# Will this change to a Trainium2 kernel pass its check?

The kernel runs 3 model parts in a row (lintf, moonenc, read2) on the 8 cores of one Trainium2 chip. It is written with Tile and Bass and kept as a source tree under src/, which a build step joins into one file. The check builds it, runs it in the instruction-level simulator with the race detector on, and compares the outputs with a reference. The source before the change passes.

## The change

~~~diff
--- a/src/common/stream.py
+++ b/src/common/stream.py
@@ -1,9 +1,18 @@
 from src.common.core import whole
 RING = 16
+VECTORS = 5
 class Stream:
     def __init__(self, k):
         self.k = k
         self.ring = [k.tc.alloc_semaphore(f"load{r}") for r in range(RING)]
+        self.own = [k.tc.alloc_semaphore(f"vector{r}") for r in range(VECTORS)]
+    def vectors(self, name, loads):
+        k, done = self.k, {}
+        with k.tc.tile_critical(name=name, done=done):
+            for n, (tensor, dst, src) in enumerate(loads):
+                k.nc.gpsimd.dma_start(out=dst, in_=src).then_inc(self.own[n], 16)
+                done[(self.own[n], 16)] = [tensor]
+            whole(done)
     def run(self, name, first, loads, pace=0, queues=1):
         k, done = self.k, {}
         with k.tc.tile_critical(name=name, done=done):
--- /dev/null
+++ b/src/common/warm.py
@@ -0,0 +1,14 @@
+from src.common.core import whole
+def inline(k, bank, count):
+    ident = k.const.ident
+    wide = ident[:].rearrange("p (o n) -> p o n", o=1).to_broadcast([128, 4, 128])
+    for _ in range(count):
+        put = k.nc.tensor.matmul(k.banks[bank][:].rearrange("p (o n) -> p o n", o=4), ident[:], wide, start=True, stop=True)
+    return put
+def run(k, bank, count):
+    done = {}
+    with k.tc.tile_critical(name="warm", done=done):
+        inline(k, bank, count).then_inc(k.e0, 1)
+        done[(k.e0, 1)] = [k.const.ident, k.banks[bank]]
+        whole(done)
+
--- a/src/lintf/attend.py
+++ b/src/lintf/attend.py
@@ -38,8 +38,8 @@
 def scalar(k, t):
     for i in range(6):
         norm1.evacuate(k, t, i)
-        if i in (2, 3):
-            for n in (0, 1) if i == 2 else (2, 3):
+        if i in (1, 2):
+            for n in (0, 1) if i == 1 else (2, 3):
                 fold.weights(k, t, n)
     qkv.scalar(k, t)
     for n in range(6, 12):
@@ -49,7 +49,7 @@
 def vector(k, t):
     for i in range(7):
         norm1.stats(k, t, i)
-        if i == 4:
+        if i == 5:
             for n in range(4, 8):
                 fold.weights(k, t, n)
             fold.biases(k, t)
--- a/src/lintf/finish.py
+++ b/src/lintf/finish.py
@@ -1,23 +1,28 @@
 from src.common.core import Alu, whole
 from src.lintf.config import OWN
-def run(k, t, x):
-    nc, done, c, b = k.nc, {}, k.const, k.banks
+def half(k, t, c, done):
+    nc, cols = k.nc, slice(512 * c, 512 * c + 512)
+    out = k.banks[c][:OWN, :]
+    nc.tensor.matmul(out, k.const.ones[:1, :OWN], k.const.b_mdown[:, cols], start=True, stop=False)
+    for r in range(8):
+        put = nc.tensor.matmul(out, k.const.ident[:OWN, :OWN], t.part[:, r, cols], start=False, stop=r == 7)
+    put.then_inc(k.mm, 1)
+    nc.vector.wait_ge(k.mm, 1)
+    nc.vector.tensor_tensor(t.y0[c][:], out, t.res[:, cols], op=Alu.add).then_inc(k.mm_d, 1)
+    done[(k.mm, 1)] = [t.part, k.const.ones, k.const.b_mdown, k.const.ident, k.banks[c]]
+    done[(k.mm_d, 1)] = [t.y0[c], t.res, k.banks[c]]
+def first(k, t, x):
+    done = {}
     with k.tc.tile_critical(name="lintf_finish", done=done):
-        for half in range(2):
-            cols = slice(512 * half, 512 * half + 512)
-            out = b[half][:OWN, :]
-            nc.tensor.matmul(out, c.ones[:1, :OWN], c.b_mdown[:, cols], start=True, stop=False)
-            for r in range(8):
-                put = nc.tensor.matmul(out, c.ident[:OWN, :OWN], t.part[:, r, cols], start=False, stop=r == 7)
-            put.then_inc(k.mm, 1)
-            if half == 0:
-                nc.tensor.nop().then_inc(k.pace, 1)
-            nc.vector.wait_ge(k.mm, half + 1)
-            nc.vector.tensor_tensor(t.y0[:, cols], out, t.res[:, cols], op=Alu.add).then_inc(k.mm_d, 1)
-        nc.vector.drain()
-        nc.vector.tensor_copy(x[:], t.y0[:, :416]).then_inc(k.e0, 1)
-        done[(k.mm, 2)] = [t.part, c.ones, c.b_mdown, c.ident, b[0], b[1]]
-        done[(k.mm_d, 2)] = [t.y0, t.res, b[0], b[1]]
-        done[(k.e0, 1)] = [t.y0, x]
+        half(k, t, 0, done)
+        k.nc.tensor.nop().then_inc(k.pace, 1)
+        k.nc.vector.drain()
+        k.nc.vector.tensor_copy(x[:], t.y0[0][:, :416]).then_inc(k.e0, 1)
+        done[(k.e0, 1)] = [t.y0[0], x]
+        whole(done)
+def second(k, t):
+    done = {}
+    with k.tc.tile_critical(name="lintf_rest", done=done):
+        half(k, t, 1, done)
         whole(done)
 
--- a/src/lintf/layer.py
+++ b/src/lintf/layer.py
@@ -21,13 +21,17 @@
             gain += exchange.scatter(cc, 0, t.part[16 * i:16 * i + 16], t.yp[i][:], "R (S a) n -> S a R n")
         exchange.arrived(cc, 0, gain, t.part)
 def finish(k, t, x):
-    last.run(k, t, x)
+    last.first(k, t, x)
+def rest(k, t):
+    last.second(k, t)
 def give(k, t):
-    every = k.nc.dram_tensor("y0_rows", [8, 96, 1024], BF)
+    every = k.nc.dram_tensor("y0_rows", [8, 96, 2, 512], BF)
     with exchange.open_(k, 1, every) as cc:
-        gain = exchange.gather(cc, 0, every[:], t.y0[:], "R p n -> S R p n")
+        gain = 0
+        for c in range(2):
+            gain += exchange.gather(cc, 0, every[:, :, c, :], t.y0[c][:], "R p n -> S R p n")
         exchange.arrived(cc, 0, gain, every)
-    return every
+    return every.rearrange("r p c n -> r p (c n)")
 def store(k, every, out):
     exchange.store_rows(k, every, out)
 
--- a/src/lintf/outproj.py
+++ b/src/lintf/outproj.py
@@ -1,4 +1,4 @@
-from src.common import constants, flips, norms
+from src.common import constants, flips, norms, warm
 from src.common.core import Alu, whole
 from src.lintf.config import EPS, KT, OWN
 FLIP_BANKS = (2, 3)
@@ -47,13 +47,14 @@
         multiply(k, t)
         residual(k, t)
         normalize(k, t)
+        warm.inline(k, 4, 10)
         flip(k, t)
         keep(k, t)
         norms.finish(k, done, 1, t.res)
         done[(k.mm, 2)] = [t.mixA, t.w_o, c.ones, c.b_o, b[0], b[1]]
         done[(k.mm_d, 2)] = [t.xr, t.res, b[0], b[1]]
         done[(k.e0, 1)] = [t.res, t.h2, k.norm.root, k.norm.shift]
-        done[(k.flip, 2)] = [t.h2, c.ident, b[2], b[3]]
+        done[(k.flip, 2)] = [t.h2, c.ident, b[2], b[3], b[4]]
         done[(k.flip_a, 1)] = [t.h2T[0], c.late_f, b[2]]
         done[(k.flip_d, 1)] = [t.h2T[1], c.late_f, b[3]]
         whole(done)
--- a/src/lintf/plan.py
+++ b/src/lintf/plan.py
@@ -24,13 +24,14 @@
         ("mix", "live", 13856, (128, 6, 128), BF),
         ("mixT", "live", 15392, (128, 8, 6, 16), BF),
         ("mixA", "live", 16928, (128, 8, 96), BF),
-        ("res", "live", 18464, (96, 1024), F32),
-        *((f"h2T{c}", "live", 22560 + 768 * c, (128, 4, 96), BF) for c in range(2)),
-        ("xr", "live", 24096, (96, 1024), BF),
-        ("h2", "live", 26144, (96, 1024), BF),
-        ("y0", "flip", 16384, (96, 1024), BF),
+        ("res", "live", 26272, (96, 1024), F32),
+        *((f"h2T{c}", "live", 24224 + 768 * c, (128, 4, 96), BF) for c in range(2)),
+        ("xr", "live", 20128, (96, 1024), BF),
+        ("h2", "live", 22176, (96, 1024), BF),
+        *((f"y0_{c}", "flip", 16384 + 1024 * c, (96, 512), BF) for c in range(2)),
     ])
     t.x = [getattr(t, f"x{i}") for i in range(6)]
+    t.y0 = [t.y0_0, t.y0_1]
     t.h2A, t.h2T = [t.h2A0, t.h2A1], [t.h2T0, t.h2T1]
     t.yp = [getattr(t, f"yp{i}") for i in range(6)]
     return t
--- a/src/moonenc/attend.py
+++ b/src/moonenc/attend.py
@@ -47,7 +47,7 @@
         outproj.run(k, t, l)
         mlp.run(k, t, l)
         norms.finish(k, done, 1, t.x)
-        done[(k.flip, 4)] = [t.h, t.mix, c.ident, b[5], b[7]]
+        done[(k.flip, 4)] = [t.h, t.mix, c.ident, b[5], b[6], b[7]]
         done[(k.flip_a, 2)] = [t.mT, t.hT, c.late_f, b[7]]
         done[(k.flip_d, 2)] = [t.mT, t.hT, c.late_f, b[5]]
         done[(k.mm, 1)] = [t.mT, weight(t, "w_o", l)]
--- a/src/moonenc/enter.py
+++ b/src/moonenc/enter.py
@@ -1,7 +1,7 @@
 from src.common import flips, norms
 from src.common.core import Alu, whole
 from src.moonenc import norm
-from src.moonenc.config import HEAD, HEADS, KP, KT, OWN, TURN, WIDTH
+from src.moonenc.config import AUG, HEAD, HEADS, KP, KT, OWN, PAD, TURN, WIDTH
 from src.moonenc.plan import weight
 ORDER = "kvq"
 FLIP_BANKS = (3, 4)
@@ -32,16 +32,29 @@
     hd = (t.hd_k, t.hd_q)[n]
     k.nc.tensor.wait_ge(k.top, n + 1)
     k.nc.tensor.wait_ge(k.exp, n + 1)
+    if n:
+        k.nc.tensor.wait_ge(k.e0, 1)
     blocks = [hd[:, 2 * p:2 * p + 2, :].rearrange("p h e -> p (h e)") for p in range(4)]
     flips.flip(k, FLIP_BANKS[n], blocks, OWN).then_inc(k.flip, 1)
-def keep(k, t, n):
-    src = k.half(FLIP_BANKS[n])[:, :4 * OWN].rearrange("p (k t) -> p k t", k=4)
-    k.nc.scalar.wait_ge(k.flip, 3 + n)
-    flips.copy_out(k.nc.scalar, (t.kT, t.qT)[n][:], src).then_inc(k.flip_a, 1)
+def keep_keys(k, t):
+    src = k.half(FLIP_BANKS[0])[:, :4 * OWN].rearrange("p (k t) -> p k t", k=4)
+    k.nc.scalar.wait_ge(k.flip, 3)
+    flips.copy_out(k.nc.scalar, t.kT[:], src).then_inc(k.flip_a, 1)
+def keep_queries(k, t):
+    for u, (engine, event) in enumerate(((k.nc.scalar, k.flip_a), (k.nc.vector, k.flip_d))):
+        rows = slice(PAD * u, PAD * u + PAD)
+        src = k.half(FLIP_BANKS[1])[rows, :4 * OWN].rearrange("p (k t) -> p k t", k=4)
+        engine.wait_ge(k.flip, 4)
+        flips.copy_out(engine, t.qT[rows, u::2, :], src).then_inc(event, 1)
+def clear(k, t):
+    k.nc.gpsimd.memset(t.hd_q[:, :, HEAD:AUG], 0.0).then_inc(k.e0, 1)
+    k.nc.gpsimd.wait_ge(k.mm, 3)
+    k.nc.gpsimd.memset(t.qM[:], 0.0).then_inc(k.e1, 1)
 def run(k, t, l):
     nc, done, c, b = k.nc, {}, k.const, k.banks
     with k.tc.tile_critical(name=f"moon_enter{l}", done=done):
         norm.run(k, t, "moonenc_g_a", l, 0, 0, 0)
+        clear(k, t)
         norm.ready(k, 0, 0)
         for n in range(3):
             project(k, t, l, n)
@@ -50,17 +63,20 @@
         flip(k, t, 0)
         nc.scalar.wait_ge(k.mm, 2)
         nc.scalar.copy(t.v[:, :, :HEAD], b[1][:OWN, :WIDTH].rearrange("p (h e) -> p h e", h=HEADS)).then_inc(k.val_a, 1)
-        keep(k, t, 0)
+        keep_keys(k, t)
         turn(k, t, 1)
         rest(k, t, 1)
         flip(k, t, 1)
-        keep(k, t, 1)
+        keep_queries(k, t)
         norms.finish(k, done, 1, t.x)
-        done[(k.flip, 4)] = [t.h, t.hd_k, t.hd_q, c.ident, b[3], b[4], b[5], b[7]]
+        done[(k.flip, 4)] = [t.h, t.hd_k, t.hd_q, c.ident, b[3], b[4], b[5], b[6], b[7]]
         done[(k.flip_a, 1)] = [b[7]]
         done[(k.flip_a, 2)] = [t.kT, b[3]]
         done[(k.flip_a, 3)] = [t.hT, c.late_f, t.qT, b[4]]
-        done[(k.flip_d, 1)] = [t.hT, c.late_f, b[5]]
+        done[(k.flip_d, 1)] = [b[5]]
+        done[(k.flip_d, 2)] = [t.hT, c.late_f, t.qT, b[4]]
+        done[(k.e0, 1)] = [t.hd_q]
+        done[(k.e1, 1)] = [t.qM]
         done[(k.mm, 3)] = [t.hT, *(weight(t, "w_" + n, l) for n in "qkv"), b[0], b[1], b[2]]
         done[(k.low, 2)] = [t.tab, b[0], b[2]]
         done[(k.top, 2)] = [t.turn, t.hd_k, t.hd_q]
--- a/src/moonenc/norm.py
+++ b/src/moonenc/norm.py
@@ -1,5 +1,6 @@
-from src.common import constants, flips, norms
+from src.common import constants, flips, norms, warm
 from src.moonenc.config import EPS, KP, KT, OWN
+WARM = 8
 BANKS = (7, 5)
 def run(k, t, gain, l, flipped, left_a, left_d):
     nc = k.nc
@@ -7,6 +8,7 @@
     norms.stats(k, 0, t.x[:], OWN, EPS)
     norms.shift(k, 0, OWN)
     norms.scale(k, 0, t.h[:], t.x[:], OWN)
+    warm.inline(k, 6, WARM)
     nc.tensor.wait_ge(k.scaled, 1)
     for g in range(2):
         nc.tensor.wait_ge((k.flip_a, k.flip_d)[g], (left_a, left_d)[g])
--- a/src/moonenc/plan.py
+++ b/src/moonenc/plan.py
@@ -21,11 +21,11 @@
         ("mx", "live", 13280, (96, 8, 2), F32),
         ("inv", "live", 13344, (96, 8), F32),
         ("kT", "live", 13376, (128, 4, 96), BF),
-        ("qT", "live", 14144, (128, 4, 96), BF),
-        ("qM", "live", 14912, (128, 4, 96), BF),
+        ("qT", "live", 14144, (128, 8, 96), BF),
         ("v", "live", 15680, (96, 8, 53), BF),
         ("h", "live", 16544, (96, 416), BF),
-        ("hT", "live", 17376, (128, 4, 96), BF),
+        ("hT", "live", 17696, (128, 4, 96), BF),
+        ("qM", "live", 16544, (128, 8, 96), BF),
         ("x", "live", 18464, (96, 416), F32),
         ("mix", "live", 26272, (96, 416), BF),
         ("mT", "live", 27104, (KP, 4, 96), BF),
--- a/src/moonenc/prepare.py
+++ b/src/moonenc/prepare.py
@@ -8,13 +8,14 @@
                 put = nc.gpsimd.tensor_copy(t.tab[:, j, :, e], t.raw[:, j, :])
         put.then_inc(k.e0, 1)
         nc.gpsimd.memset(t.hd_q[:], 0.0)
+        nc.gpsimd.memset(t.qT[:], 0.0)
         nc.gpsimd.memset(t.hd_k[:], 0.0)
-        nc.gpsimd.memset(t.v[:], 1.0)
-        nc.gpsimd.memset(t.hT[96:, 3, :], 1.0).then_inc(k.e1, 1)
+        nc.gpsimd.memset(t.v[:], 1.0).then_inc(k.e1, 1)
         nc.gpsimd.wait_ge(k.e1, 1)
+        nc.gpsimd.memset(t.hT[96:, 3, :], 1.0)
         nc.gpsimd.memset(t.hd_k[:, :, HEAD:HEAD + 1], 1.0).then_inc(k.e1, 1)
         done[(k.e0, 1)] = [t.tab, t.raw]
-        done[(k.e1, 2)] = [t.hd_q, t.hd_k, t.v, t.hT]
+        done[(k.e1, 2)] = [t.hd_q, t.qT, t.hd_k, t.v, t.hT]
         whole(done)
 assert KP >= 96
 
--- a/src/moonenc/scores.py
+++ b/src/moonenc/scores.py
@@ -3,11 +3,10 @@
 from src.moonenc.config import HEAD, OWN, PAD
 def multiply(k, t, n):
     p, u, half = n // 4, n % 2, n // 2 % 2
-    rows = slice(PAD * u, PAD * u + HEAD)
     if n >= 3:
         k.nc.tensor.wait_ge(k.score_d, n - 2)
     out = k.banks[n % 3][:OWN, :384].rearrange("p (r t) -> p r t", r=4)
-    k.nc.tensor.matmul(out, t.qT[rows, p, :], t.kA[rows, 4 * half:4 * half + 4, p, :], start=True, stop=True).then_inc(k.score, 1)
+    k.nc.tensor.matmul(out, t.qT[:, 2 * p + u, :], t.kA[:, 4 * half:4 * half + 4, p, :], start=True, stop=True).then_inc(k.score, 1)
     if n == 8:
         k.nc.tensor.nop().then_inc(k.pace, 1)
 def maximum(k, t, n):
@@ -25,5 +24,8 @@
     flips.flip(k, 7, [t.hd_q[:, 2 * p:2 * p + 2, :].rearrange("p h e -> p (h e)")], OWN).then_inc(k.flip, 1)
 def keep(k, t, p):
     k.nc.scalar.wait_ge(k.flip, p + 1)
-    flips.copy_out(k.nc.scalar, t.qM[:, p, :], k.half(7)[:, :OWN]).then_inc(k.flip_a, 1)
+    for u in range(2):
+        rows = slice(PAD * u, PAD * u + PAD)
+        put = flips.copy_out(k.nc.scalar, t.qM[rows, 2 * p + u, :], k.half(7)[rows, :OWN])
+    put.then_inc(k.flip_a, 1)
 
--- a/src/moonenc/weigh.py
+++ b/src/moonenc/weigh.py
@@ -1,18 +1,17 @@
 from src.common.core import Act, Alu
-from src.moonenc.config import AUG, HEAD, HEADS, OWN, PAD, SCALE
+from src.moonenc.config import AUG, HEAD, HEADS, OWN, SCALE
 def order(k, t, p):
     src = t.kA[:, :, p, :].rearrange("p r (i a) -> p i r a", i=6)
     k.nc.gpsimd.tensor_copy(t.kB[:, p].rearrange("p i (r a) -> p i r a", r=8), src).then_inc(k.e0, 1)
 def multiply(k, t, n):
     p, u, half = n // 4, n % 2, n // 2 % 2
-    rows = slice(PAD * u, PAD * u + AUG)
     k.nc.tensor.wait_ge(k.flip_a, p + 1)
     k.nc.tensor.wait_ge(k.e0, p + 1)
     if n >= 3:
         k.nc.tensor.wait_ge(k.exp, n - 2)
     for j in range(3):
         i = 3 * half + j
-        put = k.nc.tensor.matmul(k.banks[3 + n % 3][:, OWN * j:OWN * j + OWN], t.kB[rows, p, i, :], t.qM[rows, p, :],
+        put = k.nc.tensor.matmul(k.banks[3 + n % 3][:, OWN * j:OWN * j + OWN], t.kB[:, p, i, :], t.qM[:, 2 * p + u, :],
                                  start=True, stop=True)
     put.then_inc(k.mm, 1)
 def exp(k, t, n):
--- a/src/schedule.py
+++ b/src/schedule.py
@@ -1,4 +1,4 @@
-from src.common import constants, core, norms, stream
+from src.common import constants, core, norms, stream, warm
 from src.lintf import layer as lintf
 from src.lintf import plan as lintf_plan
 from src.moonenc import layer as moonenc
@@ -17,8 +17,8 @@
 def program(k, lt, mt, rt, ins, outs):
     weights = stream.Stream(k)
     tables = read2_plan.table_loads(rt, ins)
-    first = lintf_plan.first_loads(lt, ins) + constants.early_loads(k.const, ins)
-    n = weights.run("load_first", 0, first, queues=2)
+    weights.vectors("load_vectors", constants.early_loads(k.const, ins))
+    n = weights.run("load_first", 0, lintf_plan.first_loads(lt, ins), queues=2)
     pid = k.nc.sync.partition_id()
     norms.prepare(k)
     constants.prepare(k)
@@ -26,34 +26,39 @@
     small = lintf_plan.own_loads(lt, ins, pid) + constants.late_loads(k.const, ins) + moonenc_plan.angle_loads(mt, ins, pid)
     n = weights.run("load_small", n, small)
     lintf.attend_and_share(k, lt)
+    warm.run(k, 3, 14)
     constants.turn_late(k)
     lintf.project_and_share(k, lt)
+    warm.run(k, 4, 20)
     n = weights.run("load_moon0", n, moonenc_plan.mlp_loads(mt, ins, 0), pace=1)
     n = weights.run("load_table2", n, tables[2:4], pace=2)
     lintf.expand_and_share(k, lt)
     table.run(k, rt, 2)
+    moonenc_prepare.run(k, mt)
     lintf.finish(k, lt, mt.x)
     n = weights.run("load_table4", n, tables[4:], pace=3)
-    moonenc_prepare.run(k, mt)
     moonenc.enter_and_share(k, mt, 0)
+    lintf.rest(k, lt)
     table.run(k, rt, 3)
+    table.run(k, rt, 4)
     moonenc.attend(k, mt, 0)
     every = lintf.give(k, lt)
     moonenc.tail(k, mt, 0)
     n = weights.run("load_moon1", n, moonenc_plan.mlp_loads(mt, ins, 1) + tables[:2] + moonenc_plan.qkvo_loads(mt, ins, 1), pace=4)
     moonenc.enter_and_share(k, mt, 1)
-    table.run(k, rt, 4)
+    table.run(k, rt, 5)
+    table.run(k, rt, 0)
     moonenc.attend(k, mt, 1)
     moonenc.tail(k, mt, 1)
     n = weights.run("load_read", n, read2_plan.mlp_loads(rt, ins), pace=5)
     lintf.store(k, every, outs[0])
     moonenc.round_rows(k, mt)
     read2.enter_and_share(k, rt, mt.y1)
-    table.run(k, rt, 5)
+    table.run(k, rt, 1)
     read2.gate_and_share(k, rt)
-    table.run(k, rt, 0)
+    warm.run(k, 4, 8)
     read2.norm_and_share(k, rt)
-    table.run(k, rt, 1)
+    warm.run(k, 4, 12)
     every = moonenc.give(k, mt)
     read2.read_and_share(k, rt)
     moonenc.store(k, every, outs[1])
~~~

## Review

The change moves tiles in two plans, adds warm-up matmuls, splits the finish step and reorders table steps. src/moonenc/plan.py holds the second set of tile places. Which offsets and sizes does it give kT, qT, qM, v, h, hT, x and the weights?

~~~text
$ cat -n src/moonenc/plan.py | sed -n '1,57p'
1	import concourse.bass as bass
2	from src.common.core import BF, F32
3	from src.moonenc.config import KP
4	def place(k):
5	    rows = [(f"w_{n}{l}", "moon", 3328 * j, (KP, 4, 416), BF) for j, n in enumerate("qkvo") for l in range(2)]
6	    for l in range(2):
7	        at = 13312 + 24960 * l
8	        rows += [
9	            (f"w_up{l}", "moon", at, (KP + 1, 4, 1664), BF),
10	            (f"w_dn{l}", "moon", at + 13312, (128, 13, 416), BF),
11	            (f"b_dn{l}", "moon", at + 24128, (1, 416), BF),
12	        ]
13	    return k.arena.place_all("moon", rows + [
14	        ("kA", "live", 0, (128, 8, 4, 96), BF),
15	        ("vA", "live", 6144, (128, 6, 8, 53), BF),
16	        ("hd_k", "live", 11232, (96, 8, 64), BF),
17	        ("hd_q", "live", 12256, (96, 8, 64), BF),
18	        ("turn", "live", 20128, (96, 4, 8, 16, 2), F32),
19	        ("kB", "live", 20128, (128, 4, 6, 128), BF),
20	        ("gT", "live", 20128, (128, 13, 96), BF),
21	        ("mx", "live", 13280, (96, 8, 2), F32),
22	        ("inv", "live", 13344, (96, 8), F32),
23	        ("kT", "live", 13376, (128, 4, 96), BF),
24	        ("qT", "live", 14144, (128, 4, 96), BF),
25	        ("qM", "live", 14912, (128, 4, 96), BF),
26	        ("v", "live", 15680, (96, 8, 53), BF),
27	        ("h", "live", 16544, (96, 416), BF),
28	        ("hT", "live", 17376, (128, 4, 96), BF),
29	        ("x", "live", 18464, (96, 416), F32),
30	        ("mix", "live", 26272, (96, 416), BF),
31	        ("mT", "live", 27104, (KP, 4, 96), BF),
32	        ("pT", "live", 27872, (128, 4, 3, 96), BF),
33	        ("tab", "live", 30528, (96, 2, 16, 2), F32),
34	        ("raw", "live", 30784, (96, 2, 16), BF),
35	        ("y1", "live", 16544, (96, 416), BF),
36	    ])
37	def weight(t, name, l):
38	    return getattr(t, f"{name}{l}")
39	def loads(t, ins, l):
40	    return qkvo_loads(t, ins, l) + mlp_loads(t, ins, l)
41	def qkvo_loads(t, ins, l):
42	    out = []
43	    for n in "kvqo":
44	        w = weight(t, f"w_{n}", l)
45	        out.append((w, w[:], ins[f"moonenc_w_{n}"][l].rearrange("(p k) n -> p k n", p=KP)))
46	    return out
47	def mlp_loads(t, ins, l):
48	    up, dn, bd = (weight(t, n, l) for n in ("w_up", "w_dn", "b_dn"))
49	    return [
50	        (up, up[:KP], ins["moonenc_w_up"][l].rearrange("(p k) n -> p k n", p=KP)),
51	        (up, up[KP:, 3, :], ins["moonenc_b_up"][l].rearrange("(o n) -> o n", o=1)),
52	        (dn, dn[:], ins["moonenc_w_down"][l].rearrange("(k p) n -> p k n", p=128)),
53	        (bd, bd[:], ins["moonenc_b_down"][l].rearrange("(o n) -> o n", o=1)),
54	    ]
55	def angle_loads(t, ins, pid):
56	    return [(t.raw, t.raw[16 * i:16 * i + 16, j, :], ins[n][bass.ds(pid * 16 + 128 * i, 16), :])
57	            for j, n in enumerate(("moonenc_cos", "moonenc_sin")) for i in range(6)]
~~~

The plan places its tiles through k.arena. How does src/common/arena.py turn an area name and an offset into memory, and does it check or order overlapping tiles?

~~~text
$ cat -n src/common/arena.py | sed -n '1,33p'
1	from concourse import mybir
2	BF, F32 = mybir.dt.bfloat16, mybir.dt.float32
3	SIZE = {BF: 2, F32: 4}
4	REGIONS = {
5	    "const": (0, 6400),
6	    "moon": (6400, 64512),
7	    "table": (70912, 55296),
8	    "flip": (126208, 55296),
9	    "live": (181504, 31328),
10	}
11	TOTAL = 212832
12	BANKS = 8
13	class Arena:
14	    def __init__(self, nc):
15	        self.nc, self.base, self.placed = nc, -(-nc.sbuf_base // 32) * 32, {}
16	        self.slab = nc.sbuf_tensor("slab", [128, TOTAL // 4], F32)
17	        self.slab.__enter__()
18	    def close(self):
19	        self.slab.__exit__(None, None, None)
20	    def place(self, name, region, at, shape, dtype):
21	        first, size = REGIONS[region]
22	        need = SIZE[dtype]
23	        for n in shape[1:]:
24	            need *= n
25	        assert at % 32 == 0 and at + need <= size, f"{name}: {at} + {need} bytes in {region} ({size})"
26	        assert name not in self.placed, name
27	        self.placed[name] = self.nc.alloc_sbuf_tensor_at(name, list(shape), dtype, offset=self.base + first + at)
28	        return self.placed[name]
29	    def place_all(self, prefix, rows):
30	        out = type(prefix, (), {})()
31	        for name, region, at, shape, dtype in rows:
32	            setattr(out, name, self.place(f"{prefix}_{name}", region, at, shape, dtype))
33	        return out
~~~

Places are offsets within a region, checked for alignment, size and a new name, not for overlap. Hazards: (1) qM at 16544+1536=18080 overlaps h and hT at 17696; (2) res at 26272+4096=30368 overlaps mix, mT, pT until rest; (3) prepare now precedes finish, over lintf's mix; (4) e0/e1 counts; (5) bank 6 warm-ups. How is moon_enter ordered?

~~~text
$ cat -n src/moonenc/enter.py | sed -n '1,69p'
1	from src.common import flips, norms
2	from src.common.core import Alu, whole
3	from src.moonenc import norm
4	from src.moonenc.config import HEAD, HEADS, KP, KT, OWN, TURN, WIDTH
5	from src.moonenc.plan import weight
6	ORDER = "kvq"
7	FLIP_BANKS = (3, 4)
8	def project(k, t, l, n):
9	    w = weight(t, "w_" + ORDER[n], l)
10	    for kk in range(KT):
11	        put = k.nc.tensor.matmul(k.banks[n][:OWN, :WIDTH], t.hT[:KP, kk, :], w[:, kk, :], start=kk == 0, stop=kk == KT - 1)
12	    put.then_inc(k.mm, 1)
13	def turn(k, t, n):
14	    nc, z = k.nc, k.banks[2 * n][:OWN, :WIDTH].rearrange("p (h e) -> p h e", h=HEADS)[:, :, :TURN]
15	    hd, shape = (t.hd_k, t.hd_q)[n], [OWN, HEADS, TURN]
16	    by = [t.turn[:, 2 * n + j].rearrange("p h d e -> p h (d e)") for j in range(2)]
17	    nc.vector.wait_ge(k.mm, 1 + 2 * n)
18	    for j in range(2):
19	        table = t.tab[:, j:j + 1].rearrange("p o d e -> p o (d e)").to_broadcast(shape)
20	        put = nc.vector.tensor_tensor(by[j], z, table, op=Alu.mult)
21	    put.then_inc(k.low, 1)
22	    nc.vector.drain()
23	    cos, sin = t.turn[:, 2 * n], t.turn[:, 2 * n + 1]
24	    out = hd[:, :, :TURN].rearrange("p h (d e) -> p h d e", e=2)
25	    nc.vector.tensor_tensor(out[:, :, :, 0], cos[:, :, :, 0], sin[:, :, :, 1], op=Alu.subtract)
26	    nc.vector.tensor_tensor(out[:, :, :, 1], cos[:, :, :, 1], sin[:, :, :, 0], op=Alu.add).then_inc(k.top, 1)
27	def rest(k, t, n):
28	    z = k.banks[2 * n][:OWN, :WIDTH].rearrange("p (h e) -> p h e", h=HEADS)
29	    k.nc.scalar.wait_ge(k.low, n + 1)
30	    k.nc.scalar.copy((t.hd_k, t.hd_q)[n][:, :, TURN:HEAD], z[:, :, TURN:]).then_inc(k.exp, 1)
31	def flip(k, t, n):
32	    hd = (t.hd_k, t.hd_q)[n]
33	    k.nc.tensor.wait_ge(k.top, n + 1)
34	    k.nc.tensor.wait_ge(k.exp, n + 1)
35	    blocks = [hd[:, 2 * p:2 * p + 2, :].rearrange("p h e -> p (h e)") for p in range(4)]
36	    flips.flip(k, FLIP_BANKS[n], blocks, OWN).then_inc(k.flip, 1)
37	def keep(k, t, n):
38	    src = k.half(FLIP_BANKS[n])[:, :4 * OWN].rearrange("p (k t) -> p k t", k=4)
39	    k.nc.scalar.wait_ge(k.flip, 3 + n)
40	    flips.copy_out(k.nc.scalar, (t.kT, t.qT)[n][:], src).then_inc(k.flip_a, 1)
41	def run(k, t, l):
42	    nc, done, c, b = k.nc, {}, k.const, k.banks
43	    with k.tc.tile_critical(name=f"moon_enter{l}", done=done):
44	        norm.run(k, t, "moonenc_g_a", l, 0, 0, 0)
45	        norm.ready(k, 0, 0)
46	        for n in range(3):
47	            project(k, t, l, n)
48	        turn(k, t, 0)
49	        rest(k, t, 0)
50	        flip(k, t, 0)
51	        nc.scalar.wait_ge(k.mm, 2)
52	        nc.scalar.copy(t.v[:, :, :HEAD], b[1][:OWN, :WIDTH].rearrange("p (h e) -> p h e", h=HEADS)).then_inc(k.val_a, 1)
53	        keep(k, t, 0)
54	        turn(k, t, 1)
55	        rest(k, t, 1)
56	        flip(k, t, 1)
57	        keep(k, t, 1)
58	        norms.finish(k, done, 1, t.x)
59	        done[(k.flip, 4)] = [t.h, t.hd_k, t.hd_q, c.ident, b[3], b[4], b[5], b[7]]
60	        done[(k.flip_a, 1)] = [b[7]]
61	        done[(k.flip_a, 2)] = [t.kT, b[3]]
62	        done[(k.flip_a, 3)] = [t.hT, c.late_f, t.qT, b[4]]
63	        done[(k.flip_d, 1)] = [t.hT, c.late_f, b[5]]
64	        done[(k.mm, 3)] = [t.hT, *(weight(t, "w_" + n, l) for n in "qkv"), b[0], b[1], b[2]]
65	        done[(k.low, 2)] = [t.tab, b[0], b[2]]
66	        done[(k.top, 2)] = [t.turn, t.hd_k, t.hd_q]
67	        done[(k.exp, 2)] = [t.hd_k, t.hd_q, b[0], b[2]]
68	        done[(k.val_a, 1)] = [t.v, b[1]]
69	        whole(done)
~~~

Still open is whether bank 6, which warm-ups in norm now write, is read by something unordered. Which banks and done entries does moonenc attend use, and in what engine order?

~~~text
$ cat -n src/moonenc/attend.py | sed -n '1,57p'
1	from src.common import norms
2	from src.common.core import whole
3	from src.moonenc import mlp, outproj, scores, weigh
4	from src.moonenc.plan import weight
5	def attention(k, t, l):
6	    done, b = {}, k.banks
7	    with k.tc.tile_critical(name=f"moon_attend{l}", done=done):
8	        tensor(k, t)
9	        for p in range(4):
10	            weigh.order(k, t, p)
11	        for p in range(4):
12	            for u in range(4):
13	                scores.maximum(k, t, 4 * p + u)
14	            scores.negate(k, t, p)
15	            scores.keep(k, t, p)
16	            for u in range(4):
17	                weigh.exp(k, t, 4 * p + u)
18	        weigh.divide(k, t)
19	        done[(k.score, 16)] = [t.qT, t.kA, b[0], b[1], b[2]]
20	        done[(k.score_d, 16)] = [t.mx, b[0], b[1], b[2]]
21	        done[(k.low, 4)] = [t.mx, t.hd_q]
22	        done[(k.flip, 4)] = [t.hd_q, k.const.ident, b[7]]
23	        done[(k.flip_a, 4)] = [t.qM, b[7]]
24	        done[(k.e0, 4)] = [t.kA, t.kB]
25	        done[(k.mm, 16)] = [t.kB, t.qM, b[3], b[4], b[5]]
26	        done[(k.exp, 16)] = [t.pT, b[3], b[4], b[5]]
27	        done[(k.pv, 4)] = [t.pT, t.vA, b[6]]
28	        done[(k.pv_d, 1)] = [t.mix, t.inv, b[6]]
29	        whole(done)
30	def tensor(k, t):
31	    for n in range(7):
32	        scores.multiply(k, t, n)
33	    for p in range(4):
34	        scores.flip(k, t, p)
35	        if p < 3:
36	            scores.multiply(k, t, 4 * p + 7)
37	        if p >= 1:
38	            weigh.values(k, t, p - 1)
39	        for u in range(4):
40	            weigh.multiply(k, t, 4 * p + u)
41	            if p < 2 and u < 3:
42	                scores.multiply(k, t, 4 * p + 8 + u)
43	    weigh.values(k, t, 3)
44	def tail(k, t, l):
45	    done, c, b = {}, k.const, k.banks
46	    with k.tc.tile_critical(name=f"moon_tail{l}", done=done):
47	        outproj.run(k, t, l)
48	        mlp.run(k, t, l)
49	        norms.finish(k, done, 1, t.x)
50	        done[(k.flip, 4)] = [t.h, t.mix, c.ident, b[5], b[7]]
51	        done[(k.flip_a, 2)] = [t.mT, t.hT, c.late_f, b[7]]
52	        done[(k.flip_d, 2)] = [t.mT, t.hT, c.late_f, b[5]]
53	        done[(k.mm, 1)] = [t.mT, weight(t, "w_o", l)]
54	        done[(k.mm, 5)] = [t.hT, t.gT, weight(t, "w_up", l), weight(t, "w_dn", l), weight(t, "b_dn", l), c.ones, *b[:5]]
55	        done[(k.mm_a, 3)] = [t.gT, b[1], b[2], b[3]]
56	        done[(k.mm_d, 2)] = [t.x, b[0], b[4]]
57	        whole(done)
~~~

weigh.py multiplies kB by qM and fills banks. Which banks hold the weighted values, and which increments do engines give after reading them?

~~~text
$ cat -n src/moonenc/weigh.py | sed -n '1,37p'
1	from src.common.core import Act, Alu
2	from src.moonenc.config import AUG, HEAD, HEADS, OWN, PAD, SCALE
3	def order(k, t, p):
4	    src = t.kA[:, :, p, :].rearrange("p r (i a) -> p i r a", i=6)
5	    k.nc.gpsimd.tensor_copy(t.kB[:, p].rearrange("p i (r a) -> p i r a", r=8), src).then_inc(k.e0, 1)
6	def multiply(k, t, n):
7	    p, u, half = n // 4, n % 2, n // 2 % 2
8	    rows = slice(PAD * u, PAD * u + AUG)
9	    k.nc.tensor.wait_ge(k.flip_a, p + 1)
10	    k.nc.tensor.wait_ge(k.e0, p + 1)
11	    if n >= 3:
12	        k.nc.tensor.wait_ge(k.exp, n - 2)
13	    for j in range(3):
14	        i = 3 * half + j
15	        put = k.nc.tensor.matmul(k.banks[3 + n % 3][:, OWN * j:OWN * j + OWN], t.kB[rows, p, i, :], t.qM[rows, p, :],
16	                                 start=True, stop=True)
17	    put.then_inc(k.mm, 1)
18	def exp(k, t, n):
19	    k.nc.scalar.wait_ge(k.mm, n + 1)
20	    if n >= 4:
21	        k.nc.scalar.wait_ge(k.pv, n // 4)
22	    k.nc.scalar.activation(t.pT[:, n % 4].rearrange("p i t -> p (i t)"), k.banks[3 + n % 3][:, :3 * OWN], Act.Exp, scale=SCALE).then_inc(k.exp, 1)
23	def values(k, t, p):
24	    k.nc.tensor.wait_ge(k.exp, 4 * p + 4)
25	    for u in range(2):
26	        h = 2 * p + u
27	        for i in range(6):
28	            put = k.nc.tensor.matmul(k.banks[6][:OWN, AUG * h:AUG * h + AUG], t.pT[:, u + 2 * (i // 3), i % 3, :], t.vA[:, i, h, :],
29	                                     start=i == 0, stop=i == 5)
30	    put.then_inc(k.pv, 1)
31	def divide(k, t):
32	    nc, ps = k.nc, k.banks[6][:OWN, :AUG * HEADS].rearrange("p (h e) -> p h e", h=HEADS)
33	    nc.vector.wait_ge(k.pv, 4)
34	    nc.vector.reciprocal(t.inv[:], ps[:, :, HEAD])
35	    nc.vector.drain()
36	    inv = t.inv[:].rearrange("p (h o) -> p h o", o=1).to_broadcast([OWN, HEADS, HEAD])
37	    nc.vector.tensor_tensor(t.mix[:].rearrange("p (h e) -> p h e", h=HEADS), ps[:, :, :HEAD], inv, op=Alu.mult).then_inc(k.pv_d, 1)
~~~

scores.py reads qT, writes hd_q and keeps qM. What does negate write in hd_q, since the change clears columns HEAD to AUG on Pool and later multiplies all 128 rows?

~~~text
$ cat -n src/moonenc/scores.py | sed -n '1,28p'
1	from src.common import flips
2	from src.common.core import Alu, AX
3	from src.moonenc.config import HEAD, OWN, PAD
4	def multiply(k, t, n):
5	    p, u, half = n // 4, n % 2, n // 2 % 2
6	    rows = slice(PAD * u, PAD * u + HEAD)
7	    if n >= 3:
8	        k.nc.tensor.wait_ge(k.score_d, n - 2)
9	    out = k.banks[n % 3][:OWN, :384].rearrange("p (r t) -> p r t", r=4)
10	    k.nc.tensor.matmul(out, t.qT[rows, p, :], t.kA[rows, 4 * half:4 * half + 4, p, :], start=True, stop=True).then_inc(k.score, 1)
11	    if n == 8:
12	        k.nc.tensor.nop().then_inc(k.pace, 1)
13	def maximum(k, t, n):
14	    p, u, half = n // 4, n % 2, n // 2 % 2
15	    k.nc.vector.wait_ge(k.score, n + 1)
16	    k.nc.vector.tensor_reduce(t.mx[:, 2 * p + u, half:half + 1], k.banks[n % 3][:OWN, :384], axis=AX.X, op=Alu.max).then_inc(k.score_d, 1)
17	def negate(k, t, p):
18	    k.nc.vector.drain()
19	    k.nc.vector.tensor_reduce(t.hd_q[:, 2 * p:2 * p + 2, HEAD], t.mx[:, 2 * p:2 * p + 2, :], axis=AX.X, op=Alu.max,
20	                              negate=True).then_inc(k.low, 1)
21	def flip(k, t, p):
22	    k.nc.tensor.wait_ge(k.low, p + 1)
23	    if p:
24	        k.nc.tensor.wait_ge(k.flip_a, p)
25	    flips.flip(k, 7, [t.hd_q[:, 2 * p:2 * p + 2, :].rearrange("p h e -> p (h e)")], OWN).then_inc(k.flip, 1)
26	def keep(k, t, p):
27	    k.nc.scalar.wait_ge(k.flip, p + 1)
28	    flips.copy_out(k.nc.scalar, t.qM[:, p, :], k.half(7)[:, :OWN]).then_inc(k.flip_a, 1)
~~~

norm.py gets the warm-up matmuls on bank 6. Which wait stands before the flips, and which other banks does this helper use?

~~~text
$ cat -n src/moonenc/norm.py | sed -n '1,23p'
1	from src.common import constants, flips, norms
2	from src.moonenc.config import EPS, KP, KT, OWN
3	BANKS = (7, 5)
4	def run(k, t, gain, l, flipped, left_a, left_d):
5	    nc = k.nc
6	    gains = constants.column(k, gain, 4 * l)
7	    norms.stats(k, 0, t.x[:], OWN, EPS)
8	    norms.shift(k, 0, OWN)
9	    norms.scale(k, 0, t.h[:], t.x[:], OWN)
10	    nc.tensor.wait_ge(k.scaled, 1)
11	    for g in range(2):
12	        nc.tensor.wait_ge((k.flip_a, k.flip_d)[g], (left_a, left_d)[g])
13	        blocks = [t.h[:, n::KT] for n in (2 * g, 2 * g + 1)]
14	        flips.flip(k, BANKS[g], blocks, OWN).then_inc(k.flip, 1)
15	        engine = (nc.scalar, nc.vector)[g]
16	        engine.wait_ge(k.flip, flipped + g + 1)
17	        for j in range(2):
18	            n = 2 * g + j
19	            put = flips.gain_out(engine, t.hT[:KP, n, :], k.half(BANKS[g])[:KP, j * OWN:(j + 1) * OWN], gains[:KP, n:n + 1])
20	        put.then_inc((k.flip_a, k.flip_d)[g], 1)
21	def ready(k, left_a, left_d):
22	    k.nc.tensor.wait_ge(k.flip_a, left_a + 1)
23	    k.nc.tensor.wait_ge(k.flip_d, left_d + 1)
~~~

In clear, Pool waits for mm 3, after the h flips and hT matmuls; hT ones start at 17696+3*192=18272, past qM's end 18080; bank 6 is read in attend under pv_d 1 and also warmed in enter. Still open is how critical sections order cross-block overlaps: where do the docs describe tile_critical and done?

~~~text
$ grep -rnE 'tile_critical|done=|done map|manual_schedule' docs
(library or docs, not printed)
~~~

The moonenc reads leave open whether e0 and e1, now also raised in clear, are raised or awaited in the shared norm helper. Which semaphores and waits does src/common/norms.py use?

~~~text
$ cat -n src/common/norms.py | sed -n '1,48p'
1	from src.common.core import Act, Alu, F32
2	def place(k):
3	    return k.arena.place_all("norm", [
4	        ("st", "const", 5824, (128, 6, 2, 6), F32),
5	        ("mv", "const", 6112, (128, 6, 2), F32),
6	        ("root", "const", 6176, (128, 6), F32),
7	        ("shift", "const", 6208, (128, 6), F32),
8	        ("power", "const", 6240, (128, 1), F32),
9	    ])
10	def prepare(k):
11	    k.nc.vector.memset(k.norm.power[:], -0.5)
12	def piece(k, n, c, x, rows):
13	    k.nc.vector.bn_stats(k.norm.st[:rows, n, c, :], x)
14	def gather(k, n, parts, rows, eps):
15	    nc, t = k.nc, k.norm
16	    nc.vector.drain()
17	    nc.vector.bn_aggr(t.mv[:rows, n, :], t.st[:rows, n, :parts, :])
18	    nc.vector.drain()
19	    nc.vector.tensor_scalar_add(t.root[:rows, n:n + 1], t.mv[:rows, n, 1:2], eps).then_inc(k.stat, 1)
20	    nc.gpsimd.wait_ge(k.stat, n + 1)
21	    nc.gpsimd.tensor_tensor(t.root[:rows, n:n + 1], t.root[:rows, n:n + 1], t.power[:rows, :], op=Alu.pow).then_inc(k.rsq, 1)
22	def stats(k, n, x, rows, eps):
23	    width = x.shape[-1]
24	    parts = 2 if width > 512 else 1
25	    step = width // parts
26	    for c in range(parts):
27	        piece(k, n, c, x[:, c * step:(c + 1) * step], rows)
28	    gather(k, n, parts, rows, eps)
29	def shift(k, n, rows):
30	    nc, t = k.nc, k.norm
31	    nc.vector.wait_ge(k.rsq, n + 1)
32	    nc.vector.scalar_tensor_tensor(
33	        t.shift[:rows, n:n + 1], t.mv[:rows, n, 0:1], -1.0, t.root[:rows, n:n + 1], op0=Alu.mult, op1=Alu.mult
34	    ).then_inc(k.shift, 1)
35	def scale(k, n, h, x, rows, pool=False):
36	    nc, t = k.nc, k.norm
37	    root, minus = t.root[:rows, n:n + 1], t.shift[:rows, n:n + 1]
38	    (nc.gpsimd if pool else nc.scalar).wait_ge(k.shift, n + 1)
39	    if pool:
40	        nc.gpsimd.tensor_scalar(h, x, root, minus, op0=Alu.mult, op1=Alu.add).then_inc(k.scaled, 1)
41	    else:
42	        nc.scalar.activation(h, x, Act.Identity, bias=minus, scale=root).then_inc(k.scaled, 1)
43	def finish(k, done, count, *tensors):
44	    t = k.norm
45	    done[(k.stat, count)] = [t.st, t.mv, t.root, t.power, *tensors]
46	    done[(k.rsq, count)] = [t.root, t.power]
47	    done[(k.shift, count)] = [t.mv, t.root, t.shift]
48	    done[(k.scaled, count)] = [t.root, t.shift, *tensors]
~~~

norms.py raises stat, rsq, shift, scaled and neither e0 nor e1. Still open is the count of early loads against VECTORS = 5. What does src/common/constants.py load and prepare?

~~~text
$ cat -n src/common/constants.py | sed -n '1,80p'
1	from concourse.masks import make_identity
2	from src.common.core import Alu, BF, F32
3	COLUMNS = {
4	    "lintf_b_mup": (4, 128),
5	    "read2_g_m": (5, 128), "read2_g_out": (5, 128),
6	}
7	ROWS = sum(n for n, _ in COLUMNS.values())
8	STRAIGHT = {
9	    "lintf_g_a": (8, 128), "lintf_b_a": (8, 128), "lintf_b_q": (1, 128), "lintf_b_k": (1, 128),
10	    "lintf_g_m": (8, 128), "lintf_b_m": (8, 128),
11	    "moonenc_g_a": (8, 104), "moonenc_g_m": (8, 104),
12	}
13	FIRST = 4
14	WIDE = sum(n for n, _ in STRAIGHT.values())
15	def place(k):
16	    return k.arena.place_all("const", [
17	        ("ident", "const", 0, (128, 128), BF),
18	        ("mask", "const", 256, (128, 128), BF),
19	        ("ones", "const", 512, (128, 128), BF),
20	        ("raw", "const", 768, (ROWS, 128), BF),
21	        ("cols", "const", 1024, (128, ROWS), F32),
22	        ("early", "const", 1088, (128, 18), BF),
23	        ("late", "const", 1152, (128, WIDE - 18), BF),
24	        ("early_f", "const", 1216, (128, 18), F32),
25	        ("late_f", "const", 1312, (128, WIDE - 18), F32),
26	        ("bias", "const", 1440, (128, 4), F32),
27	        ("b_v", "const", 1472, (1, 128), BF),
28	        ("b_o", "const", 1728, (1, 1024), BF),
29	        ("b_mdown", "const", 3776, (1, 1024), BF),
30	    ])
31	def column(k, name, first=0):
32	    at = 0
33	    for other, (n, _) in COLUMNS.items():
34	        if other == name:
35	            return k.const.cols[:, at + first:at + n]
36	        at += n
37	    at = 0
38	    for other, (n, _) in STRAIGHT.items():
39	        if other == name:
40	            early = at < 18
41	            return (k.const.early_f if early else k.const.late_f)[:, at - 18 * (not early) + first:at - 18 * (not early) + n]
42	        at += n
43	    raise KeyError(name)
44	def straight(ins, names, tile):
45	    loads, at = [], 0
46	    for name in names:
47	        n, p = STRAIGHT[name]
48	        src = ins[name]
49	        layers = [src[l] for l in range(src.shape[0])] if len(src.shape) == 2 else [src]
50	        each = n // len(layers)
51	        for one in layers:
52	            loads.append((tile, tile[:p, at:at + each], one.rearrange("(p k) -> p k", k=each)))
53	            at += each
54	    return loads
55	def bias_row(ins, t, row):
56	    return (getattr(t, row), getattr(t, row)[:], ins["lintf_" + row].rearrange("(o n) -> o n", o=1))
57	def early_loads(t, ins):
58	    return straight(ins, list(STRAIGHT)[:FIRST], t.early) + [bias_row(ins, t, "b_v")]
59	def late_loads(t, ins):
60	    loads, at = straight(ins, list(STRAIGHT)[FIRST:], t.late), 0
61	    for name, (n, width) in COLUMNS.items():
62	        src = ins[name]
63	        full = src.shape[0] // width
64	        loads.append((t.raw, t.raw[at:at + full, :width], src[:full * width].rearrange("(n p) -> n p", p=width)))
65	        if full < n:
66	            rest = src.shape[0] - full * width
67	            for copy in range(width // rest):
68	                loads.append((t.raw, t.raw[at + full:at + n, copy * rest:(copy + 1) * rest], src[full * width:].rearrange("(o p) -> o p", o=1)))
69	        at += n
70	    return loads + [bias_row(ins, t, row) for row in ("b_o", "b_mdown")]
71	def prepare(k):
72	    nc, t = k.nc, k.const
73	    nc.gpsimd.memset(t.ident[:], 0.0)
74	    make_identity(nc, t.ident[:], nomemset=True)
75	    nc.gpsimd.memset(t.late[:], 0.0)
76	    nc.gpsimd.memset(t.ones[:], 1.0)
77	    nc.scalar.copy(t.early_f[:], t.early[:])
78	    nc.gpsimd.memset(t.mask[:], 1.0)
79	    nc.gpsimd.affine_select(out=t.mask[:], in_=t.mask[:], compare_op=Alu.is_ge, fill=0.0, base=0,
80	                            pattern=[[1, 128]], channel_multiplier=-1)
~~~

early_loads gives four straight rows plus b_v, five if one-dimensional. The docs grep pointed to programming-models/02-tile.md from line 118 on critical sections with done. Does the entry of a section with done wait, for every engine, on placed tensors that overlap by address?

~~~text
$ cat -n docs/trainium-docs/programming-models/02-tile.md | sed -n '118,186p'
(library or docs, not printed)
~~~

Section rules with done: at a section's edges Tile orders accesses to tensors that alloc_sbuf_tensor_at placed on shared bytes under different names, listed counts start at entry, and the kernel orders the instructions of a body against each other. Every hazard worked through on printed lines closed. Does the check on the changed kernel agree?

## Verdict

1. The change moves tiles, adds warm-up matmuls, splits lintf_finish, and moves folds, prepare and table steps.
2. The risk that weighs most is qM (16544 to 18080) over h and hT (from 17696). Disjoint bytes kept them apart before. Now clear waits mm 3, behind the h flips and the hT matmuls on Tensor. The hT ones start at 17696+3*192=18272, beyond qM. At the edges of sections Tile orders accesses to tensors that alloc_sbuf_tensor_at placed on shared bytes under different names (02-tile.md line 154), so the next h write waits for qM's readers.
3. Full-row products: prepare zeroes qT, hd_q and hd_k; clear zeroes hd_q's HEAD column before flip 1 (wait e0 1) and qM. The other head's rows and the padding add zero.
4. Res (26272 to 30368) aliases mix, mT and pT; rest precedes attend, and section edges order them. Prepare over lintf's mix is ordered likewise.
5. Counts: norms.py raises neither e0 nor e1. Listed counts start at section entry. flip_d 2 is met by norm and keep_queries. early_loads gives 4+1=5 loads for 5 semaphores.
6. Bank 6 is warmed in enter and tail, and read in attend under pv_d 1.
7. Open: strided DRAM targets in give, likely accepted.

Forecast: passes.

## The check

~~~text
tile_stack_lintf_moonenc_read2.py: 42 modules, 1686 lines
Relative error of output 0 in the simulator: 3.072e-03
Relative error of output 1 in the simulator: 3.531e-03
Relative error of output 2 in the simulator: 9.107e-03
1 passed
~~~

## What the pass rests on

The check on the changed kernel passed with relative errors 3.072e-03, 3.531e-03 and 9.107e-03, so it agreed with the verdict; the pass does not show why. The qM memset lies over h and hT inside one section, where Tile adds no waits between the body's instructions. Does removing Pool's wait for mm 3 in clear alone make the check fail, and with which message?

Inside moon_enter the Pool memset of qM (bytes 16544 to 18080 of live) covers h and the start of hT (from 17696). Pool's wait for mm 3 puts it behind Tensor's flips of h and the projections from hT. The section is raw Bass, so Tile adds no wait between its instructions. Without this wait nothing orders the memset with Scalar's write of h, Tensor's reads of h, or the writes and reads of hT, and the race detector should report a data race on these bytes.

~~~diff
--- a/src/moonenc/enter.py
+++ b/src/moonenc/enter.py
@@ -48,7 +48,6 @@
         flips.copy_out(engine, t.qT[rows, u::2, :], src).then_inc(event, 1)
 def clear(k, t):
     k.nc.gpsimd.memset(t.hd_q[:, :, HEAD:AUG], 0.0).then_inc(k.e0, 1)
-    k.nc.gpsimd.wait_ge(k.mm, 3)
     k.nc.gpsimd.memset(t.qM[:], 0.0).then_inc(k.e1, 1)
 def run(k, t, l):
     nc, done, c, b = k.nc, {}, k.const, k.banks
~~~

Likely a data race: RaceCondition in moon_enter0 between Pool's memset of qM and Scalar's write or Tensor's read of h.

~~~text
tile_stack_lintf_moonenc_read2.py: 42 modules, 1685 lines
E   concourse.bass_interp.WorkerRaceCondition: Worker process crashed during simulation: 1 (exit code 1), 2 (exit code 1), 4 (exit code 1), 5 (exit code 1), 6 (exit code 1), 7 (exit code 1), 8 (exit code 1)
E   Worker 1 raised bass_rust.RaceCondition: Single-core race (core 0)
E   WRITE(timed_kernel/moon_h_178) without proper synchronization with prior op WRITE(timed_kernel/moon_qM_180) which is Pool instruction #45, but this WRITE is only synchronized with Pool instructions through #43.
E   Prior Instruction I-1395 :  PL Memset out=[dt.bfloat16@timed_kernel/moon_qM_180_set:[[768, 128], [1, 768]]] mode=Const constant=0  update:S[e1]++1 layer=timed_kernel
E   Current Instruction I-1372 : ACT Activation wait:S[DMAHOSTGEN0_88]>=48 out=[dt.bfloat16@timed_kernel/moon_h_178_set:[[416, 96], [1, 416]]] in=[dt.float32@timed_kernel/moon_x_181_set:[[416, 96], [1, 416]], dt.float32@timed_kernel/norm_shift_110_set:[[6, 96], [1, 1]], dt.float32@timed_kernel/norm_root_109_set:[[6, 96], [1, 1]], 0] func=ActivationFunctionType.Identity  update:S[scaled]++1 layer=timed_kernel
E   Prior WRITE AP: PhysicalAccessPattern(ap=[[768, 128], [1, 768]], offset=0, dtype=dt.bfloat16, dynamic_ap_info=None, memref='timed_kernel/moon_qM_180', memsetref='timed_kernel/moon_qM_180_set', shape_register=None, bass_ap=None)
E   Current WRITE AP: PhysicalAccessPattern(ap=[[416, 96], [1, 416]], offset=0, dtype=dt.bfloat16, dynamic_ap_info=None, memref='timed_kernel/moon_h_178', memsetref='timed_kernel/moon_h_178_set', shape_register=None, bass_ap=None)
E   Shadow view of prior WRITE:911
E   Shadow view of current WRITE:912
E   Prior Instruction Traceback:
E     File "test_sim_stack_lintf_moonenc_read2.py", line 1161, in test_tile_stack_lintf_moonenc_read2
E       _rtest()
E     File "test_sim_stack_lintf_moonenc_read2.py", line 867, in test_tile_stack_lintf_moonenc_read2
E       _ret = tile_stack_lintf_moonenc_read2_kernel(tc, ins, outs)
E     File "src/main.py:13, in tile_stack_lintf_moonenc_read2_kernel
E       schedule__run(tc, ins, outs)
E     File "src/schedule.py:15, in schedule__run
E       schedule__program(k, lt, mt, rt, ins, outs)
E     File "src/schedule.py:40, in schedule__program
E       moonenc_layer__enter_and_share(k, mt, 0)
E     File "src/moonenc/layer.py:7, in moonenc_layer__enter_and_share
E       moonenc_enter__run(k, t, l)
E     File "src/moonenc/enter.py:56, in moonenc_enter__run
E       moonenc_enter__clear(k, t)
E     File "src/moonenc/enter.py:51, in moonenc_enter__clear
E       k.nc.gpsimd.memset(t.qM[:], 0.0).then_inc(k.e1, 1)
E   Current Instruction Traceback:
E     File "test_sim_stack_lintf_moonenc_read2.py", line 1161, in test_tile_stack_lintf_moonenc_read2
E       _rtest()
E     File "test_sim_stack_lintf_moonenc_read2.py", line 867, in test_tile_stack_lintf_moonenc_read2
E       _ret = tile_stack_lintf_moonenc_read2_kernel(tc, ins, outs)
E     File "src/main.py:13, in tile_stack_lintf_moonenc_read2_kernel
E       schedule__run(tc, ins, outs)
E     File "src/schedule.py:15, in schedule__run
E       schedule__program(k, lt, mt, rt, ins, outs)
E     File "src/schedule.py:40, in schedule__program
E       moonenc_layer__enter_and_share(k, mt, 0)
E     File "src/moonenc/layer.py:7, in moonenc_layer__enter_and_share
E       moonenc_enter__run(k, t, l)
E     File "src/moonenc/enter.py:55, in moonenc_enter__run
...
E     File "src/common/norms.py:42, in common_norms__scale
E       nc.scalar.activation(h, x, common_core__Act.Identity, bias=minus, scale=root).then_inc(k.scaled, 1)
E   caused by RuntimeError: in instruction I-1372: OpDebugInfo(OpDebugInfoData { op_name: None, tensorizer_id: None, filename: Some("tile_stack_lintf_moonenc_read2.py"), lineno: Some(197), bass_funcname: Some("common_norms__scale"), kernel_name: Some("test_tile_stack_lintf_moonenc_read2:timed_kernel"), 
E   (The other workers' errors are in this exception's `raised`, and on stderr.)
1 failed
~~~

## Why

In src/moonenc/plan.py the change puts qM at live bytes 16544 to 18080, over h and the start of hT. In src/moonenc/enter.py, Pool waits for mm 3 in clear before its memset of qM; Tensor raises mm to 3 after its flips of h and its projections from hT. The changed kernel passed. With that wait alone removed, the check reported RaceCondition on core 0: Scalar's write of h was not synchronized with Pool's memset of qM. The runs do not isolate the ordering against Tensor's reads or hT, nor the other parts of the change.

In these runs the kernel passed with h and qM on separate bytes, and on shared bytes with the memset behind mm 3, and it raced on shared bytes without that wait.

Read before the verdict: src/moonenc/plan.py:1-57, src/common/arena.py:1-33, src/moonenc/enter.py:1-69, src/moonenc/attend.py:1-57, src/moonenc/weigh.py:1-37, src/moonenc/scores.py:1-28, src/moonenc/norm.py:1-23, src/common/norms.py:1-48, src/common/constants.py:1-80, docs/trainium-docs/programming-models/02-tile.md:118-186.
